# Will this change to a Trainium2 kernel pass its check?

The kernel runs 3 model parts in a row (fnetl, yuan, dsdec) on the 8 cores of one Trainium2 chip. It is written with Tile and Bass and kept as a source tree under src/, which a build step joins into one file. The check builds it, runs it in the instruction-level simulator with the race detector on, and compares the outputs with a reference. The source before the change passes.

## The change

~~~diff
--- a/src/common/arena.py
+++ b/src/common/arena.py
@@ -18,13 +18,13 @@
     def __init__(self, stages):
         self.stages = {s: i for i, s in enumerate(stages)}
         self.buffers, self.parts = {}, {}
-    def add(self, name, shape, first, last, dtype=BF16, parts=1):
+    def add(self, name, shape, first, last, dtype=BF16, parts=1, axis=1):
         assert name not in self.parts, name
         self.parts[name] = parts
         shape = list(shape)
         if parts > 1:
-            assert shape[1] % parts == 0
-            shape[1] //= parts
+            assert shape[axis] % parts == 0
+            shape[axis] //= parts
         for i in range(parts):
             one = f"{name}.{i}" if parts > 1 else name
             born = first[i] if isinstance(first, tuple) else first
@@ -56,6 +56,10 @@
             return self[name][:, k]
         per = self.plan.buffers[f"{name}.0"].shape[1]
         return self[f"{name}.{k // per}"][:, k % per]
+    def block(self, name, k, b, m):
+        width = self.plan.buffers[f"{name}.0"].shape[2]
+        lo = 256 * b % width + m
+        return self[f"{name}.{256 * b // width}"][:, k, lo : lo + 255 : 2]
     def bank(self, shape, dtype=F32, name="bank"):
         n = 1
         for s in shape[1:]:
--- a/src/common/places.py
+++ b/src/common/places.py
@@ -1,31 +1,33 @@
 PLACES = {
-    "d_rope": 0, "d_pdiag": 0, "d_mix": 0, "d_h4": 0, "d_part": 0, "y_rot": 256, "d_gc": 256, "vec_raw": 512,
-    "y_cos": 512, "d_x4": 768, "d_rope_vec": 1152, "y_wg.3": 1280, "d_hid": 2304, "y_tail": 2304, "d_y": 2304,
-    "y_rows": 6400, "d_yT": 6400, "f_all0": 6784, "y_hsend": 6784, "y_sta": 6784, "d_sq": 6784, "y_mixa": 7040,
-    "y_sqa": 7296, "d_wuv": 7552, "y_rsend": 9600, "y_wd.3": 9600, "f_cen": 10880, "f_w_up.1": 11904, "y_q": 13696,
-    "y_hid": 13696, "f_y": 14976, "f_sin_d.2": 16000, "f_hid": 16000, "y_res": 17536, "d_h": 17536, "d_wg.2": 17536,
-    "d_qn": 18304, "d_krraw": 18304, "d_krrow": 18368, "d_qr": 18432, "d_wuk": 18816, "y_pa": 18816, "y_stb": 19584,
-    "f_x.3": 20096, "y_pta": 20864, "d_wukT": 20864, "y_sin": 21120, "y_sin_rows": 22144, "d_rope_rows": 22400,
-    "y_mask": 22656, "y_cos_rest": 22912, "y_cos_rows": 23040, "y_xa": 23040, "y_wg.2": 23296, "ident": 28800,
-    "y_wu.1": 29056, "ones": 34560, "f_all1": 34816, "y_n": 34816, "y_mallb": 34816, "d_wo.1": 34816,
-    "y_partb": 34816, "f_part0": 36864, "d_wo.0": 38912, "f_x.4": 39936, "y_twice": 39936, "f_sin_t": 41984,
-    "d_lat.0": 43008, "f_cos_d.1": 43264, "d_wd.1": 44288, "f_mixed": 47360, "y_recvb": 48384, "f_cos_t": 49920,
-    "f_w_up.0": 51200, "y_xallb": 51200, "f_w_down.0": 55296, "d_pall": 57856, "y_wg.0": 59392, "f_cos_d.2": 64896,
-    "y_wd.0": 64896, "y_hall": 68992, "d_wq.1": 68992, "d_wg.0": 68992, "f_xT1": 74112, "d_newT": 74496,
-    "d_opart": 74496, "d_krT": 74560, "y_sin_rest": 74752, "d_turn": 74880, "d_qsend": 75136, "d_ctx": 75264,
-    "vec": 75712, "f_x.0": 75904, "y_stallb": 75904, "y_xb": 76928, "onesf": 77952, "f_w_down.1": 78464, "d_x": 78464,
-    "y_wd.2": 79232, "f_xT0": 82560, "power": 83328, "y_wk.0": 83392, "y_wd.4": 83392, "f_g_b": 87488,
-    "y_wd.1": 87488, "f_res": 89536, "vec_rows": 90944, "d_ctxall": 91584, "y_wu.2": 91968, "f_sin_d.3": 97472,
-    "f_part1": 97472, "parts_in": 97472, "f_x.1": 101568, "d_ql": 103616, "y_stalla": 104384, "y_wg.1": 104640,
-    "d_which": 110144, "y_wu.3": 110208, "y_wu.0": 115712, "f_cos_d.3": 121216, "d_lat.2": 121216, "d_wd.3": 121216,
-    "f_cos_d.0": 125312, "d_wd.0": 125312, "d_pnew": 129408, "f_x.2": 129600, "y_xalla": 129600, "y_wv.1": 131648,
-    "y_ptb": 131648, "y_h2a": 131648, "y_sqb": 131648, "d_rotT": 131648, "d_wu.1": 131648, "y_mixb": 133696,
-    "f_own": 135744, "y_v": 135744, "vec_blocks": 137792, "y_wq.1": 137984, "y_wd.5": 137984, "y_wo.1": 142080,
-    "d_latT.2": 142080, "d_wu.2": 142080, "y_wq.0": 146176, "d_pT": 147584, "d_wd.2": 147584, "d_qrp": 150272,
-    "d_new": 150464, "f_sin_d.1": 151488, "d_lat.1": 151488, "d_wd.5": 151680, "f_n": 155584, "f_sin_d.0": 157632,
-    "d_rotn": 159680, "d_wg.1": 159680, "f_recv1": 162752, "y_h": 162752, "d_wkv": 162752, "d_latT.1": 165184,
-    "d_wu.0": 165184, "y_wo.0": 168000, "d_wu.3": 170688, "f_recv0": 172096, "y_k": 172096, "d_latT.0": 173376,
-    "d_wd.4": 176192, "y_wk.1": 177344, "y_resin": 181440, "d_wq.0": 181568, "d_wg.3": 181568, "y_wv.0": 182720,
-    "f_turned": 186816, "d_qrecv": 187712, "y_malla": 188288, "d_p": 188288, "f_b_b": 188416,
+    "f_cos_d.0": 0, "d_lat.0": 0, "d_mix": 0, "d_pall": 0, "f_cos_d.1": 4096, "d_wd.0": 6144, "y_tail": 6144,
+    "d_y": 6144, "f_cos_d.2": 8192, "d_lat.1": 8192, "y_rows": 10240, "d_yT": 10240, "f_cos_d.3": 12288,
+    "d_wd.1": 12288, "f_sin_d.0": 16384, "d_lat.2": 16384, "d_wd.2": 18432, "f_sin_d.1": 20480, "f_recv0": 24576,
+    "y_xallb": 24576, "y_partb0": 24576, "y_partb1": 29312, "f_g_b": 29824, "f_xT0": 31872, "y_cos_rows": 32512,
+    "y_wg.0": 32768, "y_recvb0": 34048, "y_wg.1": 38272, "y_recvb1": 38784, "d_x4": 43520, "y_wg.2": 43776,
+    "d_h4": 45056, "d_part": 45056, "d_hid": 45824, "y_wg.3": 49280, "y_wu.0": 54784, "y_wu.1": 60288,
+    "y_wu.2": 65792, "y_wu.3": 71296, "f_recv1": 76800, "y_wd.0": 76800, "f_w_down.0": 82048, "f_cen": 82048,
+    "y_wd.1": 82944, "f_b_b": 86144, "f_xT1": 88192, "y_sin_rows": 88832, "y_hall": 89088, "y_wd.2": 89088,
+    "y_wq.0": 94208, "y_wd.3": 95232, "f_w_down.1": 98304, "y_n": 98304, "y_hsend": 100352, "parts_in": 101376,
+    "f_w_up.0": 102400, "f_part0": 102400, "vec_rows": 106496, "d_turn": 107008, "d_rope_rows": 107264,
+    "y_wq.1": 107520, "y_ptb": 107520, "d_latT.0": 107520, "d_pT": 107520, "d_wd.3": 107520, "d_pdiag": 109056,
+    "y_pta": 109568, "y_sqa": 109568, "y_wk.0": 111616, "d_wu.0": 113664, "f_w_up.1": 115712, "f_part1": 115712,
+    "y_mallb": 115712, "d_latT.1": 115712, "d_wu.1": 119168, "f_sin_d.2": 119808, "y_twice": 119808, "y_wo.0": 123904,
+    "d_latT.2": 123904, "d_wu.2": 124672, "y_wo.1": 128000, "d_opart": 130176, "d_ctx": 130944, "y_wk.1": 132096,
+    "d_wq.0": 132096, "d_wg.0": 132096, "y_wv.0": 136192, "d_wg.1": 137600, "d_wq.1": 138240, "y_wv.1": 140288,
+    "d_krrow": 143104, "d_newT": 143232, "d_krT": 143296, "d_krraw": 143360, "f_all0": 144384, "f_y": 144384,
+    "y_hid": 144384, "y_v": 146432, "d_rotn": 148224, "d_wg.2": 148224, "f_all1": 149504, "y_h": 151296,
+    "d_wkv": 151296, "d_wukT": 153728, "d_wg.3": 153728, "f_sin_d.3": 154624, "f_hid": 154624, "y_mixa": 155776,
+    "d_h": 155776, "y_sta": 156032, "y_malla": 156416, "d_qn": 156544, "d_qr": 156672, "d_wuk": 158464,
+    "y_pa": 158464, "f_cos_t": 158720, "y_sqb": 159232, "d_rotT": 159232, "d_wu.3": 159232, "y_cos_rest": 160000,
+    "y_sin_rest": 160128, "vec_raw": 160256, "d_rope_vec": 160384, "f_res": 160512, "y_res": 160512, "y_mixb": 161792,
+    "y_resin": 161920, "y_h2a": 162816, "f_x.0": 163200, "y_q": 163200, "y_cos": 164480, "f_x.1": 165248,
+    "d_wuv": 165376, "f_x.2": 167296, "y_xalla": 167424, "d_new": 169472, "f_x.3": 170496, "y_k": 170496,
+    "d_wo.0": 170496, "y_rsend": 171776, "f_x.4": 172544, "d_wo.1": 172544, "y_sin": 173056, "f_own": 174592,
+    "d_wo.2": 174592, "f_mixed": 176640, "d_wo.3": 176640, "y_stallb": 178688, "f_sin_t": 179200, "y_xb": 179712,
+    "y_mask": 180480, "d_ql": 180736, "onesf": 181504, "y_rot": 182016, "d_gc": 182016, "d_qsend": 183040,
+    "f_n": 183616, "d_x": 183616, "y_stb": 184384, "d_p": 184384, "f_turned": 185664, "d_sq": 186496,
+    "d_qrecv": 187264, "ident": 187840, "ones": 188096, "d_ctxall": 188352, "vec": 188736, "vec_blocks": 188928,
+    "d_rope": 189120, "y_xa": 189376, "y_stalla": 189632, "d_pnew": 189888, "d_qrp": 190080, "power": 190272,
+    "d_which": 190336,
 }
 
--- a/src/common/stream.py
+++ b/src/common/stream.py
@@ -1,14 +1,15 @@
 from src.common.base import P
 RING = 10
 class Load:
-    def __init__(self, name, src, dst, clear):
-        self.name, self.src, self.dst, self.clear = name, src, dst, clear
+    def __init__(self, name, pieces, clear):
+        self.name, self.pieces, self.clear = name, pieces, clear
 class Stream:
     def __init__(self, tc, arena):
         self.tc, self.nc, self.arena, self.queue, self.issued = tc, tc.nc, arena, [], 0
         self.ring = [tc.alloc_semaphore(f"stream_{i}") for i in range(RING)]
-    def add(self, name, src, dst=None, clear=None):
-        self.queue.append(Load(name, src, dst, clear))
+    def add(self, name, *pieces, clear=None):
+        pieces = [q if isinstance(q, tuple) else (q, lambda t: t[:]) for q in pieces]
+        self.queue.append(Load(name, pieces, clear))
     def mark(self, name):
         self.queue.append(name)
     def advance(self, stage):
@@ -26,18 +27,24 @@
         self.issued += 1
         if load.clear:
             self.nc.gpsimd.memset(load.clear(tile), 0.0)
-        with self.tc.tile_critical(name=f"load_{self.issued}", done={(sem, 16): [tile]}):
-            self.nc.sync.dma_start(out=load.dst(tile) if load.dst else tile[:], in_=load.src).then_inc(sem, 16)
+        with self.tc.tile_critical(name=f"load_{self.issued}", done={(sem, 16 * len(load.pieces)): [tile]}):
+            for src, dst in load.pieces:
+                self.nc.sync.dma_start(out=dst(tile), in_=src).then_inc(sem, 16)
 def by_block(s, ins, name, key, step):
     w = ins[key].rearrange("(b p m) n -> p b m n", p=P, m=2)
     for i in range(8 // step):
-        view = lambda t: t[:].rearrange("p (b m) n -> p b m n", m=2)
-        s.add(name if step == 8 else f"{name}.{i}", w[:, i * step : (i + 1) * step], view)
-def by_rows(s, ins, name, key, tiles):
+        pieces = [(w[:, i * step : (i + 1) * step, m, :], lambda t, m=m: t[:, m::2, :]) for m in range(2)]
+        s.add(name if step == 8 else f"{name}.{i}", *pieces)
+def by_columns(s, ins, name, key, tiles, parts):
     w = ins[key]
-    rows = w.shape[0]
-    for i in range(tiles):
-        n = min(P, rows - P * i)
-        clear = (lambda t, n=n: t[: P - n, :, :]) if n < P else None
-        s.add(f"{name}.{i}", w[P * i : P * i + n, :], lambda t, n=n: t[P - n :, 0, :], clear)
+    rows, width = w.shape[0], 2048 // parts
+    full = rows // P
+    for i in range(parts):
+        cols = slice(width * i, width * (i + 1))
+        pieces = [(w[: P * full, cols].rearrange("(k p) n -> p k n", p=P), lambda t: t[:, :full, :])]
+        clear, n = None, rows - P * full
+        if n:
+            pieces.append((w[P * full :, cols], lambda t, n=n: t[P - n :, full, :]))
+            clear = lambda t, n=n: t[: P - n, full, :]
+        s.add(f"{name}.{i}", *pieces, clear=clear)
 
--- a/src/dsdec/output.py
+++ b/src/dsdec/output.py
@@ -4,7 +4,6 @@
 from src.common.rows import to_rows
 from src.dsdec.config import B, CT, HEADS, HID, KT, T
 from src.dsdec.normed import rms_columns
-COLS = [slice(256 * (o // 2) + o % 2, 256 * (o // 2 + 1), 2) for o in range(KT)]
 def mix(tc, a):
     nc = tc.nc
     bank = a.bank((P, HEADS, T))
@@ -15,7 +14,7 @@
     nc.vector.tensor_copy(a["d_mix"][:], bank[:])
     part = a.bank((P, KT, T))
     for o in range(KT):
-        chain(nc, part[:, o, :], ((a.at("d_wo", h)[:, COLS[o]], a["d_mix"][:, h, :]) for h in range(HEADS)))
+        chain(nc, part[:, o, :], ((a.block("d_wo", h, o // 2, o % 2), a["d_mix"][:, h, :]) for h in range(HEADS)))
     nc.vector.tensor_copy(a["d_opart"][:], part[:])
 def gate_up(tc, a, pool, first, second):
     nc = tc.nc
@@ -34,7 +33,7 @@
     nc = tc.nc
     part = a.bank((P, KT, T))
     for o in range(KT):
-        chain(nc, part[:, o, :], ((a.at("d_wd", j)[:, COLS[o]], a["d_hid"][:, j, :]) for j in range(6)))
+        chain(nc, part[:, o, :], ((a.block("d_wd", j, o // 2, o % 2), a["d_hid"][:, j, :]) for j in range(6)))
     nc.vector.tensor_copy(a["d_part"][:], part[:])
 def final(tc, a, out):
     nc = tc.nc
--- a/src/dsdec/plan.py
+++ b/src/dsdec/plan.py
@@ -1,5 +1,5 @@
 from src.common.base import F32, MESH, P
-from src.common.stream import by_block, by_rows
+from src.common.stream import by_block, by_columns
 from src.dsdec.config import B, C, CT, D, HEADS, HIDC, KT, KVC, ROT, ROWS, S, SEND, ST, T
 SPEC = {
     "dsdec_w_q": (None, MESH),
@@ -24,10 +24,10 @@
     p.add("d_wq", (P, KT, HEADS * 192), "y_attn", "d_q", parts=2)
     p.add("d_wkv", (P, KT * KVC + P - KVC), "y_attn", "d_q")
     p.add("d_gc", (B, C), "y_attn", "d_kv")
-    p.add("d_wo", (P, HEADS, D), "d_in", "d_mix", parts=2)
+    p.add("d_wo", (P, HEADS, D), "d_in", "d_mix", parts=4, axis=2)
     p.add("d_wg", (P, KT, HIDC), ("d_kv", "d_kv", "d_attn", "d_attn"), "d_gu", parts=4)
     p.add("d_wu", (P, KT, HIDC), "d_ctx", "d_gu", parts=4)
-    p.add("d_wd", (P, 6, D), "d_mix", "d_down", parts=6)
+    p.add("d_wd", (P, 6, D), "d_mix", "d_down", parts=4, axis=2)
     p.add("d_rope", (P, P), "start", "d_kv")
     p.add("d_turn", (P, P), "start", "f_up")
     p.add("d_rope_rows", (2, 4, 32), "start", "f_up")
@@ -64,17 +64,17 @@
     p.add("d_y", (T, D), "d_out", "d_out")
 def cache_loads(s, ins):
     for b in range(B):
-        s.add(f"d_lat.{b}", ins["dsdec_lat_past"][b].rearrange("(p t) c -> p t c", p=P), lambda x: x[:, 0])
-    s.add("d_rotn", ins["dsdec_rot_past"].rearrange("b (p t) c -> p b t c", p=P))
+        s.add(f"d_lat.{b}", (ins["dsdec_lat_past"][b].rearrange("(t p) c -> p t c", p=P), lambda x: x[:, 0]))
+    s.add("d_rotn", *[(ins["dsdec_rot_past"][b].rearrange("(t p) c -> p t c", p=P), lambda x, b=b: x[:, b]) for b in range(B)])
     s.add("d_wuk", ins["dsdec_w_uk"].rearrange("(p k) h e -> p k h e", p=P))
     s.add("d_wuv", ins["dsdec_w_uv"].rearrange("(p k) h e -> p k h e", p=P))
 def weights(s, ins):
     by_block(s, ins, "d_wq", "dsdec_w_q", 4)
     w = ins["dsdec_w_kv"].rearrange("(b p m) n -> p b (m n)", p=P, m=2)
-    s.add("d_wkv", w, lambda t: t[:, : KT * KVC].rearrange("p (b x) -> p b x", b=8), lambda t: t[:, KT * KVC :])
+    s.add("d_wkv", (w, lambda t: t[:, : KT * KVC].rearrange("p (b x) -> p b x", b=8)), clear=lambda t: t[:, KT * KVC :])
     s.add("d_gc", ins["dsdec_g_c"].rearrange("(o d) -> o d", o=1).to_broadcast([B, C]))
-    by_rows(s, ins, "d_wo", "dsdec_w_o", 2)
+    by_columns(s, ins, "d_wo", "dsdec_w_o", 2, 4)
     by_block(s, ins, "d_wg", "dsdec_w_gate", 2)
     by_block(s, ins, "d_wu", "dsdec_w_up", 2)
-    by_rows(s, ins, "d_wd", "dsdec_w_down", 6)
+    by_columns(s, ins, "d_wd", "dsdec_w_down", 6, 4)
 
--- a/src/schedule.py
+++ b/src/schedule.py
@@ -14,7 +14,6 @@
 from src.fnetl.config import CHUNKS
 from src.yuan import attend, enter, finish as yfinish, mlp as ymlp, oproj, qkv, tables
 from src.yuan import plan as yplan
-from src.yuan.mlp import SLOTS
 STAGES = ("start", "f_dft", "f_up", "f_down", "f_out", "y_qkv", "y_attn", "y_o", "y_gu", "y_down",
           "d_in", "d_q", "d_kv", "d_attn", "d_ctx", "d_mix", "d_gu", "d_down", "b_rows", "d_out", "end")
 GATHER, TO_EACH = "repeat", "rearrange"
@@ -81,16 +80,23 @@
         ex.wait(3)
         ex.wait(4)
         ymlp.scale_input(tc, a, pool, "b")
-    mlp = [project, scale] + [lambda j=j: ymlp.gate_up_b(tc, a, pool, j) for j in range(6)]
-    return Filler(mlp + [lambda r=r, m=m: ymlp.down_b(tc, a, r, m) for r, m in SLOTS])
+    mlp, banks = [project, scale], {}
+    for j in range(6):
+        mlp += [lambda j=j: ymlp.gate_b(tc, a, banks, j), lambda j=j: ymlp.up_b(tc, a, pool, banks, j)]
+    return Filler(mlp + [lambda r=r, m=m: ymlp.down_b(tc, a, r, m) for m in range(2) for r in range(8)])
+def bulk_send(a, ex, m):
+    ex.send(m, a[f"y_recvb{m}"][:], a[f"y_partb{m}"][:], TO_EACH, "R p S t -> S p R t")
 def bulk_rows(tc, a, ex, y1, outs):
-    part = a["y_partb"][:].rearrange("p s m t -> p s (m t)")
-    ex.send(0, a["y_recvb"][:].rearrange("p r m t -> p r (m t)"), part, TO_EACH, "R p S x -> S p R x")
+    nc = tc.nc
+    bulk_send(a, ex, 1)
     yfinish.tail(tc, a, outs[1])
-    ex.wait(0)
-    yfinish.rows(tc, a)
-    ex.send(1, y1.rearrange("r p t c -> r p (t c)"), a["y_rows"][:].rearrange("p t c -> p (t c)"), GATHER, "R p x -> S R p x")
-    ex.wait(1)
+    banks = yfinish.own(nc, a)
+    for m in range(2):
+        ex.wait(m)
+        yfinish.add(nc, a, banks, m)
+    yfinish.rows(nc, a, banks)
+    ex.send(2, y1.rearrange("r p t c -> r p (t c)"), a["y_rows"][:].rearrange("p t c -> p (t c)"), GATHER, "R p x -> S R p x")
+    ex.wait(2)
     yfinish.store(tc, y1, outs[1])
 def last_tokens(tc, a, s, ex, pool, cached, mlp):
     nc = tc.nc
@@ -128,8 +134,8 @@
     query.run(tc, a, lambda: cached.take(2))
     ex.send(7, a["d_qrecv"][:], a["d_qsend"][:], TO_EACH, "R p S x -> S p R x")
     cached.rest()
+    mlp.take(1)
     s.advance("d_q")
-    mlp.take(2)
     ex.wait(7)
     dattend.gather_queries(nc, a)
     newkey.rows(tc, a, pool)
@@ -140,7 +146,7 @@
     dattend.scores(nc, a, banks, 1024)
     s.advance("d_kv")
     normalized(nc, pool, banks, ROWS, SCALE)
-    mlp.take(1)
+    mlp.take(2)
     s.advance("d_attn")
     dattend.context(nc, a)
     flat = a["d_ctx"][:].rearrange("p s k h -> p s (k h)")
@@ -150,19 +156,21 @@
     ex.wait(8)
     output.mix(tc, a)
     ex.send(9, a["parts_in"][:], a["d_opart"][:], GATHER, "R p k t -> S p R k t")
-    mlp.take(2)
+    mlp.take(4)
     s.advance("d_mix")
     ex.wait(9)
 def ends(tc, a, s, ex, pool, mlp, y1, outs):
-    output.gate_up(tc, a, pool, lambda: mlp.take(6), lambda: mlp.take(2))
+    output.gate_up(tc, a, pool, lambda: mlp.take(4), lambda: mlp.take(2))
     s.advance("d_gu")
     output.down(tc, a)
-    ex.send(2, a["d_pall"][:], a["d_part"][:], GATHER, "R p k t -> S p R k t")
+    ex.send(3, a["d_pall"][:], a["d_part"][:], GATHER, "R p k t -> S p R k t")
+    mlp.take(len(mlp.pieces) - 8)
+    bulk_send(a, ex, 0)
     mlp.rest()
     s.advance("d_down")
     bulk_rows(tc, a, ex, y1, outs)
     s.advance("b_rows")
-    ex.wait(2)
+    ex.wait(3)
     output.final(tc, a, outs[2])
 def load_order(s, ins):
     fplan.loads(s, ins)
@@ -170,10 +178,10 @@
     s.mark("x1")
     fplan.late_loads(s, ins)
     yplan.attention_weights(s, ins)
+    s.mark("parts")
     yplan.gate_weights(s, ins)
-    s.mark("parts")
+    s.mark("y0")
     yplan.up_weights(s, ins)
-    s.mark("y0")
     yplan.down_weights(s, ins)
     dplan.cache_loads(s, ins)
     dplan.weights(s, ins)
@@ -204,6 +212,6 @@
             last_tokens(tc, a, s, ex, pool, cached, mlp)
             nc.sync.dma_start(out=outs[0][:, :], in_=y0[:, :])
             dsdec(tc, a, s, ex, pool, cached, mlp)
-        with exchange(tc, [a["y_recvb"][:], y1.rearrange("r p t c -> r p (t c)"), a["d_pall"][:]], 3) as ex, tc.manual_schedule(engines=ENGINES):
+        with exchange(tc, [a["y_recvb0"][:], a["y_recvb1"][:], y1.rearrange("r p t c -> r p (t c)"), a["d_pall"][:]], 4) as ex, tc.manual_schedule(engines=ENGINES):
             ends(tc, a, s, ex, pool, mlp, y1, outs)
 
--- a/src/yuan/finish.py
+++ b/src/yuan/finish.py
@@ -3,15 +3,18 @@
 from src.common.rows import to_rows
 from src.yuan.config import BULK, NEXT
 PIECES = ((0, P), (P, P), (2 * P, BULK - 2 * P))
-def rows(tc, a):
-    nc = tc.nc
+def own(nc, a):
+    banks = [a.bank((P, 2, P)) for _ in PIECES]
+    for t, ((lo, n), bank) in enumerate(zip(PIECES, banks)):
+        x = a["y_xb"][:, :, lo : lo + n] if t < 2 else a["y_xa"][:, :, :n]
+        weave(nc, [(bank[:n, m, :], x[:, m, :], a["ident"][:], m == 0) for m in range(2)])
+    return banks
+def add(nc, a, banks, m):
+    for (lo, n), bank in zip(PIECES, banks):
+        weave(nc, [(bank[:n, m, :], a[f"y_recvb{m}"][:, r, lo : lo + n], a["ident"][:], False) for r in range(8)])
+def rows(nc, a, banks):
     nc.gpsimd.memset(a["y_rows"][:, 2, :], 0.0)
-    for t, (lo, n) in enumerate(PIECES):
-        bank = a.bank((P, 2, P))
-        x = a["y_xb"][:, :, lo : lo + n] if t < 2 else a["y_xa"][:, :, :n]
-        steps = [(bank[:n, m, :], x[:, m, :], a["ident"][:], m == 0) for m in range(2)]
-        steps += [(bank[:n, m, :], a["y_recvb"][:, r, m, lo : lo + n], a["ident"][:], False) for m in range(2) for r in range(8)]
-        weave(nc, steps)
+    for t, ((_, n), bank) in enumerate(zip(PIECES, banks)):
         out = a["y_rows"][:n, t, :].rearrange("t (p m) -> t m p", m=2)
         (nc.vector.tensor_copy if t % 2 else nc.scalar.copy)(out, bank[:n, :, :])
 def store(tc, gathered, out):
--- a/src/yuan/mlp.py
+++ b/src/yuan/mlp.py
@@ -28,24 +28,25 @@
         for bank, w in zip(banks, ("y_wg", "y_wu")):
             products(nc, a, w, bank[:, j, :], "a", j)
     silu_times(nc, pool, a["y_hid"][:, :, 256:], banks[0][:], banks[1][:], "y_a")
-def gate_up_b(tc, a, pool, j):
+def gate_b(tc, a, banks, j):
+    banks[j] = [a.bank((P, 256)) for _ in range(2)]
+    products(tc.nc, a, "y_wg", banks[j][0][:], "b", j)
+def up_b(tc, a, pool, banks, j):
     nc = tc.nc
-    banks = [a.bank((P, 256)) for _ in range(2)]
-    for bank, w in zip(banks, ("y_wg", "y_wu")):
-        products(nc, a, w, bank[:], "b", j)
-    silu_times(nc, pool, a["y_hid"][:, j, :256], banks[0][:], banks[1][:], "y_b")
+    products(nc, a, "y_wu", banks[j][1][:], "b", j)
+    silu_times(nc, pool, a["y_hid"][:, j, :256], banks[j][0][:], banks[j][1][:], "y_b")
 def down_a(tc, a):
     nc = tc.nc
     bank = a.bank((P, KT, T - BULK))
     for b in range(8):
         for m in range(2):
-            pairs = [(a.at("y_wd", j)[:, 256 * b + m : 256 * (b + 1) : 2], a["y_hid"][:, j, BULK:]) for j in range(6)]
+            pairs = [(a.block("y_wd", j, b, m), a["y_hid"][:, j, BULK:]) for j in range(6)]
             chain(nc, bank[:, 2 * b + m, :], pairs)
     nc.vector.tensor_copy(a["y_pa"][:], bank[:])
 def down_b(tc, a, r, m):
     nc = tc.nc
     b = block_of(r)
     bank = a.bank((P, BULK))
-    chain(nc, bank[:], ((a.at("y_wd", j)[:, 256 * b + m : 256 * (b + 1) : 2], a["y_hid"][:, j, :BULK]) for j in range(6)))
-    (nc.vector.tensor_copy if m else nc.scalar.copy)(a["y_partb"][:, r, m, :], bank[:])
+    chain(nc, bank[:], ((a.block("y_wd", j, b, m), a["y_hid"][:, j, :BULK]) for j in range(6)))
+    (nc.vector.tensor_copy if r % 2 else nc.scalar.copy)(a[f"y_partb{m}"][:, r, :], bank[:])
 
--- a/src/yuan/plan.py
+++ b/src/yuan/plan.py
@@ -1,5 +1,5 @@
 from src.common.base import BLOCK_AXES, F32, MESH, P
-from src.common.stream import by_block, by_rows
+from src.common.stream import by_block, by_columns
 from src.yuan.config import BULK, D, HEADS, HIDC, KT, NEXT, T, TOK
 SPEC = {
     "yuan_w_q": (None, MESH),
@@ -16,7 +16,7 @@
     p.add("y_wo", (P, KT, 256), "start", "y_down", parts=2)
     p.add("y_wg", (P, KT, HIDC), "start", "d_mix", parts=4)
     p.add("y_wu", (P, KT, HIDC), "start", "d_mix", parts=4)
-    p.add("y_wd", (P, 6, D), ("y_qkv",) * 3 + ("y_attn",) * 3, "d_down", parts=6)
+    p.add("y_wd", (P, 6, D), ("y_qkv",) * 2 + ("y_attn",) * 2, "d_down", parts=4, axis=2)
     for n in ("y_cos", "y_sin"):
         p.add(f"{n}_rows", (P, 2, 64), "start", "f_up")
         p.add(f"{n}_rest", (64, 64), "start", "f_up")
@@ -51,10 +51,11 @@
     p.add("y_stalla", (8, 64), "y_qkv", "d_mix", F32)
     p.add("y_stallb", (8, 256), "y_qkv", "d_mix", F32)
     p.add("parts_in", (P, 8, KT, NEXT), "y_qkv", "d_gu")
-    p.add("y_recvb", (P, 8, 2, BULK), "d_gu", "b_rows")
     p.add("y_hid", (P, 6, T), "y_gu", "d_down")
     p.add("y_pa", (P, KT, NEXT), "y_down", "d_q")
-    p.add("y_partb", (P, 8, 2, BULK), "d_gu", "d_out")
+    for m in range(2):
+        p.add(f"y_recvb{m}", (P, 8, BULK), "d_gu", "b_rows")
+        p.add(f"y_partb{m}", (P, 8, BULK), "d_gu", "d_out")
     p.add("y_rows", (P, 3, 256), "b_rows", "b_rows")
     p.add("y_tail", (NEXT, D), "b_rows", "b_rows")
 def loads(s, ins):
@@ -74,5 +75,5 @@
 def up_weights(s, ins):
     by_block(s, ins, "y_wu", "yuan_w_up", 2)
 def down_weights(s, ins):
-    by_rows(s, ins, "y_wd", "yuan_w_down", 6)
+    by_columns(s, ins, "y_wd", "yuan_w_down", 6, 4)
 
~~~

## Review

The change re-places SBUF tiles, splits weight loads into several transfers per semaphore, splits the yuan partial sums into two tiles and reorders sends. This look asks how the arena checks overlaps of placed tiles, and how banks are handed out.

~~~text
$ cat -n src/common/arena.py | sed -n '1,80p'
1	from src.common.base import BF16, F32, P
2	from src.common.places import PLACES
3	SBUF_BYTES = 188 * 1024
4	BANK_BYTES = 2048
5	BANKS = 8
6	def size_of(dtype):
7	    return 4 if dtype == F32 else 2
8	class Buffer:
9	    def __init__(self, name, shape, dtype, first, last):
10	        self.name, self.shape, self.dtype, self.first, self.last, self.at = name, list(shape), dtype, first, last, None
11	        n = size_of(dtype)
12	        for s in self.shape[1:]:
13	            n *= s
14	        self.bytes = (n + 63) // 64 * 64
15	    def meets(self, other):
16	        return self.first <= other.last and other.first <= self.last
17	class Plan:
18	    def __init__(self, stages):
19	        self.stages = {s: i for i, s in enumerate(stages)}
20	        self.buffers, self.parts = {}, {}
21	    def add(self, name, shape, first, last, dtype=BF16, parts=1):
22	        assert name not in self.parts, name
23	        self.parts[name] = parts
24	        shape = list(shape)
25	        if parts > 1:
26	            assert shape[1] % parts == 0
27	            shape[1] //= parts
28	        for i in range(parts):
29	            one = f"{name}.{i}" if parts > 1 else name
30	            born = first[i] if isinstance(first, tuple) else first
31	            self.buffers[one] = Buffer(one, shape, dtype, self.stages[born], self.stages[last])
32	    def place(self):
33	        buffers = list(self.buffers.values())
34	        assert PLACES.keys() == self.buffers.keys(), sorted(PLACES.keys() ^ self.buffers.keys())
35	        for b in buffers:
36	            b.at = PLACES[b.name]
37	            assert b.at + b.bytes <= SBUF_BYTES, f"{b.name} ends at {b.at + b.bytes}"
38	        for i, b in enumerate(buffers):
39	            for o in buffers[:i]:
40	                assert not (b.meets(o) and b.at < o.at + o.bytes and o.at < b.at + b.bytes), f"{b.name} and {o.name} collide"
41	    def free_after(self, name):
42	        b = self.buffers[name]
43	        older = [o.last for o in self.buffers.values() if o is not b and o.at < b.at + b.bytes and b.at < o.at + o.bytes and o.last < b.first]
44	        return max(older, default=-1)
45	class Arena:
46	    def __init__(self, tc, plan, sbuf, psum):
47	        self.tc, self.plan, self.sbuf, self.psum, self.tiles = tc, plan, sbuf, psum, {}
48	    def __getitem__(self, name):
49	        if name not in self.tiles:
50	            b = self.plan.buffers[name]
51	            self.tiles[name] = self.sbuf.tile(b.shape, b.dtype, name=name, offset=b.at)
52	        return self.tiles[name]
53	    def at(self, name, k):
54	        parts = self.plan.parts[name]
55	        if parts == 1:
56	            return self[name][:, k]
57	        per = self.plan.buffers[f"{name}.0"].shape[1]
58	        return self[f"{name}.{k // per}"][:, k % per]
59	    def bank(self, shape, dtype=F32, name="bank"):
60	        n = 1
61	        for s in shape[1:]:
62	            n *= s
63	        assert n * size_of(dtype) <= BANK_BYTES and shape[0] <= P
64	        return self.psum.tile(list(shape), dtype, name=name, tag="bank")
65	class Scratch:
66	    def __init__(self, small, work):
67	        self.small, self.work = small, work
68	    def tile(self, shape, dtype, name):
69	        n = size_of(dtype)
70	        for s in shape[1:]:
71	            n *= s
72	        return (self.work if n > 1024 else self.small).tile(shape, dtype, name=name)
~~~

Plan.place (lines 32-40) refuses placed tiles whose stage spans and bytes both overlap. Hazards to settle: the semaphore reuse in the stream ring, and tile spans. This look asks how the second half of src/schedule.py orders the filler pieces, sends, waits and stage advances, since the change moves several of them.

~~~text
$ cat -n src/schedule.py | sed -n '80,159p'
80	    def scale():
81	        ex.wait(3)
82	        ex.wait(4)
83	        ymlp.scale_input(tc, a, pool, "b")
84	    mlp = [project, scale] + [lambda j=j: ymlp.gate_up_b(tc, a, pool, j) for j in range(6)]
85	    return Filler(mlp + [lambda r=r, m=m: ymlp.down_b(tc, a, r, m) for r, m in SLOTS])
86	def bulk_rows(tc, a, ex, y1, outs):
87	    part = a["y_partb"][:].rearrange("p s m t -> p s (m t)")
88	    ex.send(0, a["y_recvb"][:].rearrange("p r m t -> p r (m t)"), part, TO_EACH, "R p S x -> S p R x")
89	    yfinish.tail(tc, a, outs[1])
90	    ex.wait(0)
91	    yfinish.rows(tc, a)
92	    ex.send(1, y1.rearrange("r p t c -> r p (t c)"), a["y_rows"][:].rearrange("p t c -> p (t c)"), GATHER, "R p x -> S R p x")
93	    ex.wait(1)
94	    yfinish.store(tc, y1, outs[1])
95	def last_tokens(tc, a, s, ex, pool, cached, mlp):
96	    nc = tc.nc
97	    bulk = attend.Bulk(nc, a, pool)
98	    attention = Filler(bulk.pieces())
99	    bank = attend.last_scores(nc, a)
100	    bulk.scores(0)
101	    attend.last_mix(nc, a, attend.last_weights(nc, a, pool, bank))
102	    ex.send(0, a["y_malla"][:], a["y_mixa"][:], GATHER, "R p m t -> S p R m t")
103	    attention.take(3)
104	    s.advance("y_attn")
105	    ex.wait(0)
106	    oproj.run(tc, a, "a")
107	    ex.send(1, a["y_xalla"][:], a["y_xa"][:], GATHER, "R p m t -> S p R m t")
108	    ex.send(5, a["y_stalla"][:], a["y_sta"][:], GATHER, "R p t -> S (R p) t")
109	    attention.rest()
110	    ex.send(2, a["y_mallb"][:], a["y_mixb"][:], GATHER, "R p m t -> S p R m t")
111	    s.advance("y_o")
112	    ex.wait(1)
113	    ex.wait(5)
114	    ymlp.scale_input(tc, a, pool, "a")
115	    ymlp.gate_up_a(tc, a, pool)
116	    cached.take(2)
117	    s.advance("y_gu")
118	    ymlp.down_a(tc, a)
119	    ex.send(6, a["parts_in"][:], a["y_pa"][:], GATHER, "R p k t -> S p R k t")
120	    mlp.take(1)
121	    cached.take(3)
122	    s.advance("y_down")
123	    ex.wait(6)
124	def dsdec(tc, a, s, ex, pool, cached, mlp):
125	    nc = tc.nc
126	    query.enter(tc, a, pool, lambda: cached.take(4))
127	    s.advance("d_in")
128	    query.run(tc, a, lambda: cached.take(2))
129	    ex.send(7, a["d_qrecv"][:], a["d_qsend"][:], TO_EACH, "R p S x -> S p R x")
130	    cached.rest()
131	    s.advance("d_q")
132	    mlp.take(2)
133	    ex.wait(7)
134	    dattend.gather_queries(nc, a)
135	    newkey.rows(tc, a, pool)
136	    banks = []
137	    for lo in (0, 512):
138	        dattend.scores(nc, a, banks, lo)
139	    newkey.columns(tc, a)
140	    dattend.scores(nc, a, banks, 1024)
141	    s.advance("d_kv")
142	    normalized(nc, pool, banks, ROWS, SCALE)
143	    mlp.take(1)
144	    s.advance("d_attn")
145	    dattend.context(nc, a)
146	    flat = a["d_ctx"][:].rearrange("p s k h -> p s (k h)")
147	    ex.send(8, a["d_ctxall"][:].rearrange("p r k h -> p r (k h)"), flat, TO_EACH, "R p S x -> S p R x")
148	    s.advance("d_ctx")
149	    mlp.take(2)
150	    ex.wait(8)
151	    output.mix(tc, a)
152	    ex.send(9, a["parts_in"][:], a["d_opart"][:], GATHER, "R p k t -> S p R k t")
153	    mlp.take(2)
154	    s.advance("d_mix")
155	    ex.wait(9)
156	def ends(tc, a, s, ex, pool, mlp, y1, outs):
157	    output.gate_up(tc, a, pool, lambda: mlp.take(6), lambda: mlp.take(2))
158	    s.advance("d_gu")
159	    output.down(tc, a)
~~~

Lines 120 to 153 plus the patch leave gate and up pieces to the d_gu stage, past the d_mix end of y_wg and y_wu. This look asks how Filler.take counts and where take is called.

~~~text
$ grep -rnE 'def take|def rest|pieces|y_wg|y_wu|\.take\(|y_recvb|y_partb|d_x4|d_h4' src
src/schedule.py:74:def mlp_pieces(tc, a, ex, pool):
src/schedule.py:87:    part = a["y_partb"][:].rearrange("p s m t -> p s (m t)")
src/schedule.py:88:    ex.send(0, a["y_recvb"][:].rearrange("p r m t -> p r (m t)"), part, TO_EACH, "R p S x -> S p R x")
src/schedule.py:98:    attention = Filler(bulk.pieces())
src/schedule.py:103:    attention.take(3)
src/schedule.py:116:    cached.take(2)
src/schedule.py:120:    mlp.take(1)
src/schedule.py:121:    cached.take(3)
src/schedule.py:126:    query.enter(tc, a, pool, lambda: cached.take(4))
src/schedule.py:128:    query.run(tc, a, lambda: cached.take(2))
src/schedule.py:132:    mlp.take(2)
src/schedule.py:143:    mlp.take(1)
src/schedule.py:149:    mlp.take(2)
src/schedule.py:153:    mlp.take(2)
src/schedule.py:157:    output.gate_up(tc, a, pool, lambda: mlp.take(6), lambda: mlp.take(2))
src/schedule.py:203:            cached, mlp = Filler(cache.pieces(tc, a)), mlp_pieces(tc, a, ex, pool)
src/schedule.py:207:        with exchange(tc, [a["y_recvb"][:], y1.rearrange("r p t c -> r p (t c)"), a["d_pall"][:]], 3) as ex, tc.manual_schedule(engines=ENGINES):
src/common/places.py:2:    "d_rope": 0, "d_pdiag": 0, "d_mix": 0, "d_h4": 0, "d_part": 0, "y_rot": 256, "d_gc": 256, "vec_raw": 512,
src/common/places.py:3:    "y_cos": 512, "d_x4": 768, "d_rope_vec": 1152, "y_wg.3": 1280, "d_hid": 2304, "y_tail": 2304, "d_y": 2304,
src/common/places.py:9:    "y_mask": 22656, "y_cos_rest": 22912, "y_cos_rows": 23040, "y_xa": 23040, "y_wg.2": 23296, "ident": 28800,
src/common/places.py:10:    "y_wu.1": 29056, "ones": 34560, "f_all1": 34816, "y_n": 34816, "y_mallb": 34816, "d_wo.1": 34816,
src/common/places.py:11:    "y_partb": 34816, "f_part0": 36864, "d_wo.0": 38912, "f_x.4": 39936, "y_twice": 39936, "f_sin_t": 41984,
src/common/places.py:12:    "d_lat.0": 43008, "f_cos_d.1": 43264, "d_wd.1": 44288, "f_mixed": 47360, "y_recvb": 48384, "f_cos_t": 49920,
src/common/places.py:13:    "f_w_up.0": 51200, "y_xallb": 51200, "f_w_down.0": 55296, "d_pall": 57856, "y_wg.0": 59392, "f_cos_d.2": 64896,
src/common/places.py:18:    "y_wd.1": 87488, "f_res": 89536, "vec_rows": 90944, "d_ctxall": 91584, "y_wu.2": 91968, "f_sin_d.3": 97472,
src/common/places.py:19:    "f_part1": 97472, "parts_in": 97472, "f_x.1": 101568, "d_ql": 103616, "y_stalla": 104384, "y_wg.1": 104640,
src/common/places.py:20:    "d_which": 110144, "y_wu.3": 110208, "y_wu.0": 115712, "f_cos_d.3": 121216, "d_lat.2": 121216, "d_wd.3": 121216,
src/common/ordering.py:2:    def __init__(self, pieces=()):
src/common/ordering.py:3:        self.pieces = list(pieces)
src/common/ordering.py:4:    def add(self, *pieces):
src/common/ordering.py:5:        self.pieces += pieces
src/common/ordering.py:6:    def take(self, n):
src/common/ordering.py:7:        for _ in range(min(n, len(self.pieces))):
src/common/ordering.py:8:            self.pieces.pop(0)()
src/common/ordering.py:9:    def rest(self):
src/common/ordering.py:10:        self.take(len(self.pieces))
src/dsdec/output.py:25:    nc.vector.tensor_copy(a["d_x4"][:], bank[:])
src/dsdec/output.py:26:    rms_columns(nc, a, pool, a["d_x4"][:], a["d_h4"][:], "dsdec_g_m", first)
src/dsdec/output.py:30:            chain(nc, bank[:, j, :], ((a.at(w, k)[:, HID[j] : HID[j] + P], a["d_h4"][:, k, :]) for k in range(KT)))
src/dsdec/output.py:43:    nc.vector.tensor_tensor(a["d_yT"][:], bank[:], a["d_x4"][:], ALU.add)
(55 lines in all)
~~~

Filler.take pops one piece per count (ordering.py 6-8). By the patch, takes of 1, 1, 2, 2 and 4 before advance d_mix use 10 of the 14 pieces that stand ahead of the down pieces, so gate and up of j 4 and 5 run in ends. This look asks where dsdec output.gate_up calls its two filler callbacks and which tiles it writes before and after them.

~~~text
$ cat -n src/dsdec/output.py | sed -n '1,55p'
1	from src.common.base import ALU, P
2	from src.common.gates import silu_times
3	from src.common.pe import chain
4	from src.common.rows import to_rows
5	from src.dsdec.config import B, CT, HEADS, HID, KT, T
6	from src.dsdec.normed import rms_columns
7	COLS = [slice(256 * (o // 2) + o % 2, 256 * (o // 2 + 1), 2) for o in range(KT)]
8	def mix(tc, a):
9	    nc = tc.nc
10	    bank = a.bank((P, HEADS, T))
11	    ctx = a["d_ctxall"][:].rearrange("p r (c b) h -> p r c b h", b=B)
12	    for h in range(HEADS):
13	        out = bank[:, h, :].rearrange("p (r b) -> p r b", b=B)
14	        chain(nc, out, ((a["d_wuv"][:, c, h, :], ctx[:, :, c, :, h]) for c in range(CT)))
15	    nc.vector.tensor_copy(a["d_mix"][:], bank[:])
16	    part = a.bank((P, KT, T))
17	    for o in range(KT):
18	        chain(nc, part[:, o, :], ((a.at("d_wo", h)[:, COLS[o]], a["d_mix"][:, h, :]) for h in range(HEADS)))
19	    nc.vector.tensor_copy(a["d_opart"][:], part[:])
20	def gate_up(tc, a, pool, first, second):
21	    nc = tc.nc
22	    bank = a.bank((P, KT, T))
23	    pairs = [(a["ident"][:], a["d_x"][:])] + [(a["ident"][:], a["parts_in"][:, r, :, :]) for r in range(8)]
24	    chain(nc, bank[:], pairs)
25	    nc.vector.tensor_copy(a["d_x4"][:], bank[:])
26	    rms_columns(nc, a, pool, a["d_x4"][:], a["d_h4"][:], "dsdec_g_m", first)
27	    banks = [a.bank((P, 6, T)) for _ in range(2)]
28	    for bank, w in zip(banks, ("d_wg", "d_wu")):
29	        for j in range(6):
30	            chain(nc, bank[:, j, :], ((a.at(w, k)[:, HID[j] : HID[j] + P], a["d_h4"][:, k, :]) for k in range(KT)))
31	    silu_times(nc, pool, a["d_hid"][:], banks[0][:], banks[1][:], "d_a")
32	    second()
33	def down(tc, a):
34	    nc = tc.nc
35	    part = a.bank((P, KT, T))
36	    for o in range(KT):
37	        chain(nc, part[:, o, :], ((a.at("d_wd", j)[:, COLS[o]], a["d_hid"][:, j, :]) for j in range(6)))
38	    nc.vector.tensor_copy(a["d_part"][:], part[:])
39	def final(tc, a, out):
40	    nc = tc.nc
41	    bank = a.bank((P, KT, T))
42	    chain(nc, bank[:], ((a["ident"][:], a["d_pall"][:, r, :, :]) for r in range(8)))
43	    nc.vector.tensor_tensor(a["d_yT"][:], bank[:], a["d_x4"][:], ALU.add)
44	    to_rows(nc, a, a["d_yT"], a["d_y"], T, (nc.vector.tensor_copy, nc.scalar.copy))
45	    nc.sync.dma_start(out=out[:, :], in_=a["d_y"][:])
~~~

Patched y_recvb0 spans 34048 to 38784 over y_wg.0. This look asks where the documents describe tiles at fixed offsets, their release, and a read after release.

~~~text
$ grep -rnE 'offset=|[Oo]verlap|released|use.after|stale' docs
(library or docs, not printed)
~~~

This look asks which y_wg and y_wu tiles the gate and up products read.

~~~text
$ cat -n src/yuan/mlp.py | sed -n '1,51p'
1	from src.common.base import ALU, F32, P, block_of
2	from src.common.consts import EPS, column
3	from src.common.gates import silu_times
4	from src.common.norms import rsqrt, spread
5	from src.common.pe import chain
6	from src.yuan.config import BULK, D, GROUPS, HID, KT, T
7	H2 = {"a": "y_h2a", "b": "y_xallb"}
8	SLOTS = [(r, m) for r in range(8) for m in range(2)]
9	def scale_input(tc, a, pool, g):
10	    nc = tc.nc
11	    n = GROUPS[g][1]
12	    rows, cols = min(n, P), (n + P - 1) // P
13	    total = a.bank((rows, cols))
14	    for i in range(cols):
15	        chain(nc, total[:, i : i + 1], [(a[f"y_stall{g}"][:, P * i : P * i + rows], a["onesf"][:8, 0:1])])
16	    compact = pool.tile([rows, cols], F32, name=f"y_rms{g}")
17	    rsqrt(nc, a, compact[:], total[:], 1.0 / D, EPS)
18	    everywhere = spread(nc, a, pool, compact, n)
19	    for r, m in SLOTS:
20	        gain = column(a, "yuan_g_m", 2 * block_of(r) + m)
21	        nc.vector.scalar_tensor_tensor(a[H2[g]][:, r, m, :], a[f"y_xall{g}"][:, r, m, :], gain, everywhere[:], ALU.mult, ALU.mult)
22	def products(nc, a, w, out, g, j):
23	    chain(nc, out, ((a.at(w, 2 * block_of(r) + m)[:, HID[j] : HID[j] + P], a[H2[g]][:, r, m, :]) for r, m in SLOTS))
24	def gate_up_a(tc, a, pool):
25	    nc = tc.nc
26	    banks = [a.bank((P, 6, 64)) for _ in range(2)]
27	    for j in range(6):
28	        for bank, w in zip(banks, ("y_wg", "y_wu")):
29	            products(nc, a, w, bank[:, j, :], "a", j)
30	    silu_times(nc, pool, a["y_hid"][:, :, 256:], banks[0][:], banks[1][:], "y_a")
31	def gate_up_b(tc, a, pool, j):
32	    nc = tc.nc
33	    banks = [a.bank((P, 256)) for _ in range(2)]
34	    for bank, w in zip(banks, ("y_wg", "y_wu")):
35	        products(nc, a, w, bank[:], "b", j)
36	    silu_times(nc, pool, a["y_hid"][:, j, :256], banks[0][:], banks[1][:], "y_b")
37	def down_a(tc, a):
38	    nc = tc.nc
39	    bank = a.bank((P, KT, T - BULK))
40	    for b in range(8):
41	        for m in range(2):
42	            pairs = [(a.at("y_wd", j)[:, 256 * b + m : 256 * (b + 1) : 2], a["y_hid"][:, j, BULK:]) for j in range(6)]
43	            chain(nc, bank[:, 2 * b + m, :], pairs)
44	    nc.vector.tensor_copy(a["y_pa"][:], bank[:])
45	def down_b(tc, a, r, m):
46	    nc = tc.nc
47	    b = block_of(r)
48	    bank = a.bank((P, BULK))
49	    chain(nc, bank[:], ((a.at("y_wd", j)[:, 256 * b + m : 256 * (b + 1) : 2], a["y_hid"][:, j, :BULK]) for j in range(6)))
50	    (nc.vector.tensor_copy if m else nc.scalar.copy)(a["y_partb"][:, r, m, :], bank[:])
~~~

One matching line is docs/trainium-docs/programming-models/02-tile.md, line 48. The plan lines 17-18 give y_wg and y_wu an end at d_mix while mlp.py line 23 reads every row part of them for each j. This look asks what Tile does with a tile read after a later overlapping tile is written.

~~~text
$ cat -n docs/trainium-docs/programming-models/02-tile.md | sed -n '25,84p'
(library or docs, not printed)
~~~

The page 02-tile.md, line 48, says that a tile placed by offset is not written for the first time until every tile that was written before it on those bytes has been used for the last time. The patch puts d_x4 at 43520 over y_wg.1, 38272 plus 5504. This look asks whether PE needs d_x4 before the callback meanwhile.

~~~text
$ cat -n src/dsdec/normed.py | sed -n '1,20p'
1	from src.common.base import ACT, ALU, F32, P
2	from src.common.consts import EPS, columns
3	from src.common.norms import rsqrt, spread
4	from src.common.pe import chain
5	from src.dsdec.config import D, KT, T
6	def rms_columns(nc, a, pool, x, out, gain, meanwhile):
7	    nc.scalar.activation(a["d_sq"][:], x, ACT.Square)
8	    total = a.bank((T, 1))
9	    chain(nc, total[:], ((a["d_sq"][:, k, :], a["ones"][:, 0:1]) for k in range(KT)))
10	    scaled = pool.tile([P, KT, T], F32, name="d_scaled")
11	    g = columns(a, gain).unsqueeze(2).to_broadcast([P, KT, T])
12	    nc.vector.tensor_tensor(scaled[:], x, g, ALU.mult)
13	    r = pool.tile([T, 1], F32, name="d_rms")
14	    rsqrt(nc, a, r[:], total[:], 1.0 / D, EPS)
15	    meanwhile()
16	    everywhere = spread(nc, a, pool, r, T)
17	    nc.vector.tensor_tensor(out, scaled[:], everywhere[:].unsqueeze(1).to_broadcast([P, KT, T]), ALU.mult)
~~~

In normed.py lines 7-15 the d_sq chain stands before meanwhile. This look asks which engine chain and weave run on, to settle the order of gate products behind the d_sq chain.

~~~text
$ cat -n src/common/pe.py | sed -n '1,30p'
1	def chain(nc, out, pairs, first=True, last=True):
2	    pairs = list(pairs)
3	    for i, (lhsT, rhs) in enumerate(pairs):
4	        nc.tensor.matmul(out, lhsT=lhsT, rhs=rhs, start=first and i == 0, stop=last and i == len(pairs) - 1)
5	def weave(nc, steps):
6	    for out, lhsT, rhs, opens in steps:
7	        nc.tensor.matmul(out, lhsT=lhsT, rhs=rhs, start=opens, stop=True, skip_group_check=True)
8	def flip(nc, out, block, ident):
9	    nc.tensor.transpose(out, block, ident)
~~~

This look asks for the values of HIDC, HID, KT and BULK in src/yuan/config.py; HIDC and KT enter the size of y_wg.1.

~~~text
$ grep -rnE = src/yuan/config.py
1:T = 320
2:D = 2048
3:KT = D // 128
4:HEADS = 2
5:E = 128
6:HIDC = 5504 // 8
7:SCALE = 0.088388348
8:TOK = T // 8
9:TILES = ((0, 128), (128, 128), (256, 64))
10:HID = (0, 128, 256, 384, 512, HIDC - 128)
11:TWICE = 640 - HID[5]
12:MASKED = -1e30
13:NEXT = 24
14:BULK = T - NEXT
15:GROUPS = {"a": (256, 64), "b": (0, 256)}
~~~

With HIDC 688 each y_wg part takes 4 times 688 times 2, or 5504 bytes, so y_wg.1 ends at 43776. This look asks what docs say of manual_schedule keeping program order.

~~~text
$ grep -rnE 'manual_schedule|Deadlock detected' docs/trainium-docs/programming-models
(library or docs, not printed)
~~~

By line 184 of 02-tile.md, each engine listed for a manual_schedule region (every engine if none are listed) issues the region's instructions in written order. This look turns to the stream hazard and asks where the documents say how tile_critical counts increments named in done, because patched loads of two pieces raise one semaphore by 32.

~~~text
$ grep -rnE done= docs/trainium-docs/programming-models
(library or docs, not printed)
~~~

02-tile.md line 147 counts done values from each section's entry. The open question is whether the d_x4 wait closes a cycle in the run.

## Verdict

1. The change splits each gate_up_b into gate_b and up_b: project, scale and twelve halves, 14 pieces. The takes before advance d_mix become 1, 1, 2, 2 (schedule.py line 149, unchanged) and 4, or 10 pieces. Gate and up of j 4 and 5 fall to ends, in meanwhile. The old takes 1+2+1+2+2 ran all 8 pieces first.
2. yuan/plan.py lines 17-18 still end y_wg at d_mix, so Plan.place lets d_gu tiles share its bytes. y_wg.1 lies at 38272 to 43776 (4*688*2 = 5504 bytes); d_x4 starts at 43520.
3. output.py line 25 writes d_x4 on the vector engine. Its first write must wait for the last use of y_wg.1, which is gate_b of j 5 (mlp.py line 23 reads all row parts).
4. That product stands on the tensor engine behind the d_sq chain (normed.py line 9). The chain waits for Square (line 7), which reads d_x4. In manual order this is a cycle. y_recvb0 at 34048 also lies on bytes of y_wg.0, and the window is declared at line 207, before these reads; its effect was not traced.
5. Stream counts: done values count from each section's entry, so 32 on a shared semaphore is sound. Banks and the reordered sends in ends were not fully traced and stay open; the cycle weighs most and is likely refused by the build.

Forecast: deadlock.

## The check

~~~text
tile_stack_fnetl_yuan_dsdec.py: 38 modules, 1423 lines
E   concourse.bass_interp.DeadlockException: Deadlock detected!
E   Tile y_recvb0_2570 (needed by I-2573, InstRemoteDMABroadcastHostgenTriggerAnt from src/common/exchange.py:13) is waiting for a slot of tag 'offset=34048 bytes=4736 bufs=1 align_bytes=32' of pool 'arena' (bufs=1); live tiles on the bytes of that tag's free slots: y_wg.0_776, y_wg.1_782.
E   Tile y_recvb1_2571 (needed by I-2573, InstRemoteDMABroadcastHostgenTriggerAnt from src/common/exchange.py:13) is waiting for a slot of tag 'offset=38784 bytes=4736 bufs=1 align_bytes=32' of pool 'arena' (bufs=1); live tiles on the bytes of that tag's free slots: y_wg.1_782.
E   Tile d_x4_2587 (needed by I-2588, InstTensorCopy from src/dsdec/output.py:24) is waiting for a slot of tag 'offset=43520 bytes=1536 bufs=1 align_bytes=32' of pool 'arena' (bufs=1); live tiles on the bytes of that tag's free slots: y_wg.1_782, y_wg.2_788.
E   If tiles on the same bytes must be live at the same time, give one of them other bytes, for example with offset= or a larger ring window.
Core 0 deadlocked waiting for tile slot y_recvb0_2570 (space=SB, bytes=606208, tag=Some("offset=34048 bytes=4736 bufs=1 align_bytes=32_arena_95")) in I-2573
Core 0 deadlocked waiting for tile slot y_recvb1_2571 (space=SB, bytes=606208, tag=Some("offset=38784 bytes=4736 bufs=1 align_bytes=32_arena_95")) in I-2573
Core 0 deadlocked waiting for tile slot d_x4_2587 (space=SB, bytes=196608, tag=Some("offset=43520 bytes=1536 bufs=1 align_bytes=32_arena_95")) in I-2588
(cores stuck: [0]; every core's waits and its program are in check.log)
1 failed
~~~

## Finding the cause

The build stopped with a tile slot deadlock: y_recvb0, y_recvb1 and d_x4 wait for bytes of live y_wg.0, y_wg.1 and y_wg.2. This look asks how the takes stand in the changed src/schedule.py, to bring all twelve gate and up halves before advance d_mix.

~~~text
$ cat -n src/schedule.py | sed -n '100,175p'
100	    yfinish.store(tc, y1, outs[1])
101	def last_tokens(tc, a, s, ex, pool, cached, mlp):
102	    nc = tc.nc
103	    bulk = attend.Bulk(nc, a, pool)
104	    attention = Filler(bulk.pieces())
105	    bank = attend.last_scores(nc, a)
106	    bulk.scores(0)
107	    attend.last_mix(nc, a, attend.last_weights(nc, a, pool, bank))
108	    ex.send(0, a["y_malla"][:], a["y_mixa"][:], GATHER, "R p m t -> S p R m t")
109	    attention.take(3)
110	    s.advance("y_attn")
111	    ex.wait(0)
112	    oproj.run(tc, a, "a")
113	    ex.send(1, a["y_xalla"][:], a["y_xa"][:], GATHER, "R p m t -> S p R m t")
114	    ex.send(5, a["y_stalla"][:], a["y_sta"][:], GATHER, "R p t -> S (R p) t")
115	    attention.rest()
116	    ex.send(2, a["y_mallb"][:], a["y_mixb"][:], GATHER, "R p m t -> S p R m t")
117	    s.advance("y_o")
118	    ex.wait(1)
119	    ex.wait(5)
120	    ymlp.scale_input(tc, a, pool, "a")
121	    ymlp.gate_up_a(tc, a, pool)
122	    cached.take(2)
123	    s.advance("y_gu")
124	    ymlp.down_a(tc, a)
125	    ex.send(6, a["parts_in"][:], a["y_pa"][:], GATHER, "R p k t -> S p R k t")
126	    mlp.take(1)
127	    cached.take(3)
128	    s.advance("y_down")
129	    ex.wait(6)
130	def dsdec(tc, a, s, ex, pool, cached, mlp):
131	    nc = tc.nc
132	    query.enter(tc, a, pool, lambda: cached.take(4))
133	    s.advance("d_in")
134	    query.run(tc, a, lambda: cached.take(2))
135	    ex.send(7, a["d_qrecv"][:], a["d_qsend"][:], TO_EACH, "R p S x -> S p R x")
136	    cached.rest()
137	    mlp.take(1)
138	    s.advance("d_q")
139	    ex.wait(7)
140	    dattend.gather_queries(nc, a)
141	    newkey.rows(tc, a, pool)
142	    banks = []
143	    for lo in (0, 512):
144	        dattend.scores(nc, a, banks, lo)
145	    newkey.columns(tc, a)
146	    dattend.scores(nc, a, banks, 1024)
147	    s.advance("d_kv")
148	    normalized(nc, pool, banks, ROWS, SCALE)
149	    mlp.take(2)
150	    s.advance("d_attn")
151	    dattend.context(nc, a)
152	    flat = a["d_ctx"][:].rearrange("p s k h -> p s (k h)")
153	    ex.send(8, a["d_ctxall"][:].rearrange("p r k h -> p r (k h)"), flat, TO_EACH, "R p S x -> S p R x")
154	    s.advance("d_ctx")
155	    mlp.take(2)
156	    ex.wait(8)
157	    output.mix(tc, a)
158	    ex.send(9, a["parts_in"][:], a["d_opart"][:], GATHER, "R p k t -> S p R k t")
159	    mlp.take(4)
160	    s.advance("d_mix")
161	    ex.wait(9)
162	def ends(tc, a, s, ex, pool, mlp, y1, outs):
163	    output.gate_up(tc, a, pool, lambda: mlp.take(4), lambda: mlp.take(2))
164	    s.advance("d_gu")
165	    output.down(tc, a)
166	    ex.send(3, a["d_pall"][:], a["d_part"][:], GATHER, "R p k t -> S p R k t")
167	    mlp.take(len(mlp.pieces) - 8)
168	    bulk_send(a, ex, 0)
169	    mlp.rest()
170	    s.advance("d_down")
171	    bulk_rows(tc, a, ex, y1, outs)
172	    s.advance("b_rows")
173	    ex.wait(3)
174	    output.final(tc, a, outs[2])
175	def load_order(s, ins):
~~~

This look asks which instructions of check.log wait on d_x4.

~~~text
$ grep -rnE 'y_wg|y_wu|y_xallb|y_partb|waiting for' check.log
2:Core 0, ins I-2590, InstActivation from src/dsdec/normed.py:7 deadlocked waiting for instruction I-2588, InstTensorCopy from src/dsdec/output.py:24 to complete in instruction I-2590
3:Core 0, ins I-2592, InstMatmult from src/common/pe.py:4 deadlocked waiting for instruction I-2590, InstActivation from src/dsdec/normed.py:7 to complete in instruction I-2592
4:Core 0, ins I-2593, InstMatmult from src/common/pe.py:4 deadlocked waiting for instruction I-2590, InstActivation from src/dsdec/normed.py:7 to complete in instruction I-2593
5:Core 0, ins I-2593, InstMatmult from src/common/pe.py:4 deadlocked waiting for instruction I-2592, InstMatmult from src/common/pe.py:4 to start in instruction I-2593
6:Core 0, ins I-2594, InstMatmult from src/common/pe.py:4 deadlocked waiting for instruction I-2590, InstActivation from src/dsdec/normed.py:7 to complete in instruction I-2594
7:Core 0, ins I-2594, InstMatmult from src/common/pe.py:4 deadlocked waiting for instruction I-2593, InstMatmult from src/common/pe.py:4 to start in instruction I-2594
8:Core 0, ins I-2595, InstMatmult from src/common/pe.py:4 deadlocked waiting for instruction I-2590, InstActivation from src/dsdec/normed.py:7 to complete in instruction I-2595
9:Core 0, ins I-2595, InstMatmult from src/common/pe.py:4 deadlocked waiting for instruction I-2594, InstMatmult from src/common/pe.py:4 to start in instruction I-2595
10:Core 0, ins I-2596, InstMatmult from src/common/pe.py:4 deadlocked waiting for instruction I-2590, InstActivation from src/dsdec/normed.py:7 to complete in instruction I-2596
11:Core 0, ins I-2596, InstMatmult from src/common/pe.py:4 deadlocked waiting for instruction I-2595, InstMatmult from src/common/pe.py:4 to start in instruction I-2596
12:Core 0, ins I-2597, InstMatmult from src/common/pe.py:4 deadlocked waiting for instruction I-2590, InstActivation from src/dsdec/normed.py:7 to complete in instruction I-2597
13:Core 0, ins I-2597, InstMatmult from src/common/pe.py:4 deadlocked waiting for instruction I-2596, InstMatmult from src/common/pe.py:4 to start in instruction I-2597
14:Core 0, ins I-2598, InstMatmult from src/common/pe.py:4 deadlocked waiting for instruction I-2590, InstActivation from src/dsdec/normed.py:7 to complete in instruction I-2598
15:Core 0, ins I-2598, InstMatmult from src/common/pe.py:4 deadlocked waiting for instruction I-2597, InstMatmult from src/common/pe.py:4 to start in instruction I-2598
16:Core 0, ins I-2599, InstMatmult from src/common/pe.py:4 deadlocked waiting for instruction I-2590, InstActivation from src/dsdec/normed.py:7 to complete in instruction I-2599
17:Core 0, ins I-2599, InstMatmult from src/common/pe.py:4 deadlocked waiting for instruction I-2598, InstMatmult from src/common/pe.py:4 to start in instruction I-2599
18:Core 0, ins I-2600, InstMatmult from src/common/pe.py:4 deadlocked waiting for instruction I-2590, InstActivation from src/dsdec/normed.py:7 to complete in instruction I-2600
[cut]
~~~

This look asks for every reader of y_xallb, y_wg and y_wu by name in src/yuan, so that a moved take meets no other end of a span.

~~~text
$ grep -rnE 'y_wg|y_wu|y_xall|y_hid|y_stb|y_sq' src/yuan
src/yuan/mlp.py:7:H2 = {"a": "y_h2a", "b": "y_xallb"}
src/yuan/mlp.py:21:        nc.vector.scalar_tensor_tensor(a[H2[g]][:, r, m, :], a[f"y_xall{g}"][:, r, m, :], gain, everywhere[:], ALU.mult, ALU.mult)
src/yuan/mlp.py:28:        for bank, w in zip(banks, ("y_wg", "y_wu")):
src/yuan/mlp.py:30:    silu_times(nc, pool, a["y_hid"][:, :, 256:], banks[0][:], banks[1][:], "y_a")
src/yuan/mlp.py:33:    products(tc.nc, a, "y_wg", banks[j][0][:], "b", j)
src/yuan/mlp.py:36:    products(nc, a, "y_wu", banks[j][1][:], "b", j)
src/yuan/mlp.py:37:    silu_times(nc, pool, a["y_hid"][:, j, :256], banks[j][0][:], banks[j][1][:], "y_b")
src/yuan/mlp.py:43:            pairs = [(a.block("y_wd", j, b, m), a["y_hid"][:, j, BULK:]) for j in range(6)]
src/yuan/mlp.py:50:    chain(nc, bank[:], ((a.block("y_wd", j, b, m), a["y_hid"][:, j, :BULK]) for j in range(6)))
src/yuan/plan.py:17:    p.add("y_wg", (P, KT, HIDC), "start", "d_mix", parts=4)
src/yuan/plan.py:18:    p.add("y_wu", (P, KT, HIDC), "start", "d_mix", parts=4)
src/yuan/plan.py:44:        p.add(f"y_sq{g}", (P, 2, n), stage, stage)
src/yuan/plan.py:49:    p.add("y_xalla", (P, 8, 2, 64), "y_qkv", "d_mix")
src/yuan/plan.py:50:    p.add("y_xallb", (P, 8, 2, 256), "y_qkv", "d_mix")
src/yuan/plan.py:54:    p.add("y_hid", (P, 6, T), "y_gu", "d_down")
src/yuan/plan.py:74:    by_block(s, ins, "y_wg", "yuan_w_gate", 2)
src/yuan/plan.py:76:    by_block(s, ins, "y_wu", "yuan_w_up", 2)
src/yuan/oproj.py:11:    nc.scalar.activation(a[f"y_sq{g}"][:], a[f"y_x{g}"][:], ACT.Square)
src/yuan/oproj.py:13:    chain(nc, total[:], ((a["ones"][:, 0:1], a[f"y_sq{g}"][:, m, :]) for m in range(2)))
~~~

This look asks what banks and instructions the scores and context of dsdec use around the two takes that are to grow.

~~~text
$ cat -n src/dsdec/attend.py | sed -n '1,60p'
1	from src.common.base import ALU, BF16, P
2	from src.common.pe import chain, flip, weave
3	from src.common.softmax import normalized
4	from src.dsdec.config import B, CT, HEADS, QCOLS, ROT, ROWS, S, SCALE, ST
5	def gather_queries(nc, a):
6	    n = CT * HEADS * B
7	    for b in range(B):
8	        out = a["d_ql"][:, b, :, :16].rearrange("p c (r h) -> p r c h", h=2)
9	        nc.vector.tensor_copy(out, a["d_qrecv"][:, :, :n].rearrange("p r (c h b) -> p r c h b", c=CT, b=B)[:, :, :, :, b])
10	        out = a["d_qrp"][:, b, :16].rearrange("p (r h) -> p r h", h=2)
11	        nc.scalar.copy(out, a["d_qrecv"][:ROT, :, n:QCOLS].rearrange("p r (h b) -> p r h b", b=B)[:, :, :, b])
12	def score_steps(a, bank, lo, n):
13	    for i in range(CT + 1):
14	        for b in range(B):
15	            if i < CT:
16	                query, keys = a["d_ql"][:, b, i, :], a.at("d_latT", b)[:, i, lo : lo + n] if n > 1 else a["d_newT"][:, i, b : b + 1]
17	            else:
18	                query, keys = a["d_qrp"][:, b, :], a["d_rotT"][:, b, lo : lo + n] if n > 1 else a["d_krT"][:, b : b + 1]
19	            yield bank[32 * b : 32 * b + 32, :], query, keys, i == 0
20	def scores(nc, a, banks, lo):
21	    n = min(512, S + 1 - lo)
22	    bank = a.bank((ROWS, n))
23	    weave(nc, score_steps(a, bank, lo, n))
24	    banks.append((a["d_p"][:, lo : lo + n], bank[:]))
25	def context(nc, a):
26	    turned = a.bank((P, ST, ROWS), BF16)
27	    for t in range(ST):
28	        flip(nc, turned[:, t, :], a["d_p"][:, t * P : (t + 1) * P], a["ident"][:ROWS, :ROWS])
29	    nc.vector.tensor_scalar(a["d_pdiag"][:], a["ident"][:ROWS, :ROWS], a["d_p"][:, S : S + 1], None, ALU.mult)
30	    nc.vector.tensor_copy(a["d_pT"][:], turned[:])
31	    last = a.bank((B, ROWS))
32	    chain(nc, last[:], [(a["d_which"][:], a["d_pdiag"][:])])
33	    nc.scalar.copy(a["d_pnew"][:B, :], last[:])
34	    bank = a.bank((P, CT, B, 16))
35	    for b in range(B):
36	        for c in range(CT):
37	            pairs = [(a.at("d_lat", b)[:, t, c::CT], a["d_pT"][:, t, 32 * b : 32 * b + 16]) for t in range(ST)]
38	            pairs.append((a["d_new"][:, c::CT], a["d_pnew"][:, 32 * b : 32 * b + 16]))
39	            chain(nc, bank[:, c, b, :], pairs)
40	    nc.vector.tensor_copy(a["d_ctx"][:], bank[:].rearrange("p c b (s h) -> p s (c b) h", h=2))
~~~

The changed schedule lines 126, 137, 149, 155 and 159 take 1, 1, 2, 2 and 4 pieces, and check.log lines 2-7 show Square at normed.py 7 waiting for the d_x4 copy, and matrix products waiting for Square or for one another. This run is to show whether the remaining four halves, moved ahead of line 160, end the cycle.

The message names y_recvb0, y_recvb1 and d_x4, which wait for bytes of live y_wg.0, y_wg.1 and y_wg.2. The change makes 14 pieces up to the last up_b, but src/schedule.py lines 126, 137, 149, 155 and 159 take 1, 1, 2, 2 and 4, or 10. Gate and up of j 4 and 5 thus run from the callback at line 163, after y_wg should have ended at d_mix. The d_x4 copy waits for the last read of y_wg.1; that product follows the d_sq chain, which waits for Square on d_x4. Line 155 kept its take(2), now two halves instead of two whole pieces, and line 149 does not make up for the piece that line 137 gave up.

~~~diff
--- a/src/schedule.py
+++ b/src/schedule.py
@@ -146,13 +146,13 @@
     dattend.scores(nc, a, banks, 1024)
     s.advance("d_kv")
     normalized(nc, pool, banks, ROWS, SCALE)
-    mlp.take(2)
+    mlp.take(4)
     s.advance("d_attn")
     dattend.context(nc, a)
     flat = a["d_ctx"][:].rearrange("p s k h -> p s (k h)")
     ex.send(8, a["d_ctxall"][:].rearrange("p r k h -> p r (k h)"), flat, TO_EACH, "R p S x -> S p R x")
     s.advance("d_ctx")
-    mlp.take(2)
+    mlp.take(4)
     ex.wait(8)
     output.mix(tc, a)
     ex.send(9, a["parts_in"][:], a["d_opart"][:], GATHER, "R p k t -> S p R k t")
~~~

The takes become 1, 1, 4, 4 and 4, or 14, so the last y_wg and y_wu reads precede advance d_mix and the last exchange. The build then likely orders the kernel, and the check likely passes on all three outputs.

~~~text
tile_stack_fnetl_yuan_dsdec.py: 38 modules, 1423 lines
Relative error of output 0 in the simulator: 3.906e-03
Relative error of output 1 in the simulator: 7.314e-03
Relative error of output 2 in the simulator: 7.977e-03
1 passed
~~~

The fix was run again with one part left out at a time (lines of the changed kernel):
- src/schedule.py:149: needed; without it: E   concourse.bass_interp.DeadlockException: Deadlock detected!
- src/schedule.py:155: needed; without it: E   concourse.bass_interp.DeadlockException: Deadlock detected!

## Why

Splitting gate_up_b of src/yuan/mlp.py makes 14 pieces ahead of the down pieces, but the mlp takes in src/schedule.py before advance("d_mix") covered 10; gate and up of j 4 and 5 fell to the callback in ends. The build stopped: y_recvb0, y_recvb1 and d_x4 waited for bytes of live y_wg tiles. For d_x4, the copy waits for y_wg.1 and y_wg.2, whose last products stand behind the d_sq chain, which waits for Square, which waits for the copy. With takes of 4 at lines 149 and 155 the check passed; with either left out it deadlocked again. The runs do not isolate d_x4 from the receive tiles.

In the source before the change and the version that passed, these takes covered every gate and up piece of the filler; in the versions that deadlocked they fell short.

Read before the verdict: src/common/arena.py:1-80, src/schedule.py:80-159, src/dsdec/output.py:1-55, src/yuan/mlp.py:1-51, docs/trainium-docs/programming-models/02-tile.md:25-84, src/dsdec/normed.py:1-20, src/common/pe.py:1-30.
